# Will this change to a Trainium2 kernel pass its check?

The kernel runs 3 model parts in a row (siglip, confl, internlm) on the 8 cores of one Trainium2 chip. It is written with Tile and Bass and kept as a source tree under src/, which a build step joins into one file. The check builds it, runs it in the instruction-level simulator with the race detector on, and compares the outputs with a reference. The source before the change passes.

## The change

~~~diff
--- a/src/common/attn.py
+++ b/src/common/attn.py
@@ -1,5 +1,5 @@
 from concourse import mybir
-from src.common.order import aps, banks, sems
+from src.common.order import aps, banks, busy, sems
 OP, AF, AX = mybir.AluOpType, mybir.ActivationFunctionType, mybir.AxisListType
 def on_dve(i):
     return i + 1 - (i + 1) // 4
@@ -66,9 +66,10 @@
                 op = nc.vector.tensor_tensor(out, ps[lo:hi, :, 0:dh], part, OP.mult)
             op.then_inc(mo, 1)
     done = {
+        (pv, 2 * len(groups)): aps(PT, v, e.c.ones_b) + banks(e, 4, 5, 6, 7),
         (ss, 8): aps(*tensors["qk"]) + banks(e, 0, 1), (tt, 8): aps(P, e.c.ident_b) + banks(e, 2, 3), (mx, 8): aps(tensors["small"]) + banks(e, 0, 1),
         (pp, 8): aps(P, tensors["small"]) + banks(e, 0, 1), (ev, 6): aps(PT) + banks(e, 2, 3), (ea, 2): aps(PT) + banks(e, 2, 3),
-        (pv, 2 * len(groups)): aps(PT, v) + banks(e, 4, 5, 6, 7), (mo, 6 * len(groups)): aps(tensors["small"], *tensors["send"]) + banks(e, 4, 5, 6, 7),
+        (mo, 6 * len(groups)): aps(tensors["small"], *tensors["send"]) + banks(e, 4, 5, 6, 7),
         **tensors["fill"],
     }
     with e.tc.tile_critical(done=done):
@@ -82,6 +83,7 @@
             turn(i)
             if i + 2 < 8:
                 score(i + 2)
+                busy(e, 7, 2)
             if i >= 1 and (i - 1) % 4 == 3:
                 empty(i - 1)
             if i % 4 != 3:
--- a/src/common/exchange.py
+++ b/src/common/exchange.py
@@ -4,10 +4,10 @@
     def _sem(self):
         self.used += 1
         return self.cc.sems[self.used - 1]
-    def gather(self, every, mine):
+    def gather(self, every, mine, hold=False):
         sem = self._sem()
         inc = self.cc.remote_dma_broadcast_einops(every, mine, remote_sem=sem, repeat="R p f -> S p R f")
-        self.cc.wait_inc(sem, inc, acquire=[every])
+        self.cc.wait_inc(sem, inc, acquire=[every], block_collective=hold)
     def scatter(self, recv, send):
         sem = self._sem()
         inc = self.cc.remote_dma_broadcast_einops(
--- a/src/common/norm.py
+++ b/src/common/norm.py
@@ -5,15 +5,15 @@
     return row.unsqueeze(1).to_broadcast([128, K, W])
 def spread(cols, W):
     return cols.unsqueeze(2).to_broadcast([128, cols.shape[1], W])
-def ln_columns(e, x, xm, K, W, gain, bias, eps, outs, t, bank, used, after, spare=None):
+def ln_columns(e, x, xm, K, W, gain, bias, eps, outs, t, bank, used, after, spare=None, dve_only=False):
     nc, c, A = e.nc, e.c, e.A
     pe, dv, ac = sems(e, "pe", "dv", "ac")
     D, cut = K * 128, K // 2
     half = ((0, cut), (cut, K))
     cen, cb, sq, rs = t.cen[:, 0:K, 0:W], t.cb[:, 0:K, 0:W], t.sq[:, 0:K, 0:W], c.rs[:, 0:W]
     mean, var = A.f32(bank[0], W), A.f32(bank[1], W)
-    on_dve = [2, (K - cut + 1) // 2]
-    on_act = [cut - 2, K - cut - on_dve[1]]
+    on_dve = [cut, K - cut] if dve_only else [2, (K - cut + 1) // 2]
+    on_act = [cut - on_dve[0], K - cut - on_dve[1]]
     nd, na = 5 + sum(on_dve), 4 + sum(on_act)
     done = {
         (pe, 1): aps(c.ones_b, *used["x"]) + banks(e, bank[0]),
@@ -21,9 +21,12 @@
         (dv, 2): aps(*used["x"]) + banks(e, bank[0]),
         (dv, 4 + on_dve[0]): aps(*used["out"][0]), (dv, nd): aps(t.cen, t.cb, c.rs, *used["out"][1], *used["cols"]),
         (ac, 3): aps(t.sq, c.eps) + banks(e, bank[1]),
-        (ac, 3 + on_act[0]): aps(*used["out"][0]), (ac, na - 1): aps(t.cen, t.cb, c.rs, *used["out"][1], *used["cols"]),
         (ac, na): aps(c.scrap),
     }
+    done[(ac, 3)] += aps(t.cen, c.rs)
+    if not dve_only:
+        done[(ac, 3 + on_act[0])] = aps(*used["out"][0])
+        done[(ac, na - 1)] = aps(t.cb, *used["out"][1], *used["cols"])
     if spare is not None:
         done[(pe, 3)] = banks(e, spare)
     with e.tc.tile_critical(done=done):
@@ -53,7 +56,8 @@
             nc.vector.tensor_tensor(cb[:, a:b, :], cen[:, a:b, :], over(rs, b - a, W), OP.mult).then_inc(dv, 1)
             n += 1
             nc.vector.wait_ge(dv, n)
-            nc.scalar.wait_ge(dv, n)
+            if not dve_only:
+                nc.scalar.wait_ge(dv, n)
             for k in range(a, b):
                 o, g, bb = outs[i][:, k - a, :], gain[:, k : k + 1], bias[:, k : k + 1]
                 if k - a < on_dve[i]:
--- a/src/confl/conv.py
+++ b/src/confl/conv.py
@@ -25,8 +25,8 @@
                     for k in range(K):
                         h = (s.hw0, s.hw1)[k // 4][:, k % 4, :]
                         nc.tensor.matmul(ps[:, j, :], lhsT=(s.pw1a, s.pw1b)[k // 4][:, k % 4, m * 128 : (m + 1) * 128], rhs=h, start=k == 0, stop=False)
-                    pick = e.c.ident_b[0:16, m : m + 1].to_broadcast([16, WW])
-                    op = nc.tensor.matmul(ps[:, j, :], lhsT=s.rows2[0:16, :], rhs=pick, start=False, stop=True)
+                    pick = e.c.ident_b[:, m : m + 1].to_broadcast([128, WW])
+                    op = nc.tensor.matmul(ps[:, j, :], lhsT=s.rows2[:], rhs=pick, start=False, stop=True)
                 op.then_inc(pe, 1)
             sig = s.sig[:, 4 * g : 4 * g + 4, :]
             nc.scalar.wait_ge(pe, 2 * g + 1)
@@ -58,7 +58,7 @@
     nc, s = e.nc, e.cf
     nc.gpsimd.tensor_tensor(s.xb[:], s.xa[:, :, PAD : PAD + W], norm.spread(vec(s, "b_pw2"), W), OP.add)
     used = {"x": [s.cv, s.xm], "out": [[s.hn0], [s.hn1]], "cols": [s.cols]}
-    norm.ln_columns(e, s.cv, s.xm, K, W, vec(s, "g_dw"), vec(s, "b_dw"), 1, [s.hn0, s.hn1], s, [4, 5], used, AF.Silu, spare=6)
+    norm.ln_columns(e, s.cv, s.xm, K, W, vec(s, "g_dw"), vec(s, "b_dw"), 1, [s.hn0, s.hn1], s, [4, 5], used, AF.Silu, spare=6, dve_only=True)
     for i, hn in enumerate((s.hn0, s.hn1)):
         nc.scalar.activation(s.us[:, 4 * i : 4 * i + 4, :], hn[:], AF.Silu)
     used = {"src": [s.us], "x": [s.xb], "cols": [], "out": [s.xf], "copy": [s.xm]}
--- a/src/confl/load.py
+++ b/src/confl/load.py
@@ -7,6 +7,7 @@
 def rows(e):
     s, i = e.cf, e.ins
     e.stream.rows(s.rows, [(i["confl_" + n][:], 8, 128) for n in VEC])
+    e.nc.gpsimd.memset(s.rows2[:], 0.0)
     e.stream.rows(s.rows2, [(i["confl_" + n][:], r, 128) for n, r in VEC2])
     e.stream.load(s.rows3, [(s.rows3[0:120, :], i["confl_taps"].rearrange("j (k p) -> (j k) p", p=128))])
     e.stream.load(s.cst, [(s.cst[:, n, :, :], i["confl_" + c].rearrange("(t p) f -> p t f", p=128)) for n, c in enumerate(("cos", "sin"))])
--- a/src/confl/out.py
+++ b/src/confl/out.py
@@ -7,9 +7,13 @@
     s = e.cf
     used = {"x": [s.xf, s.xm], "out": [[s.yT], [s.yT]], "cols": [s.cols]}
     outs = [s.yT[:, 0:4, :], s.yT[:, 4:8, :]]
-    norm.ln_columns(e, s.xf, s.xm, K, W, vec(s, "g_out"), vec(s, "b_out"), 1, outs, s, [1, 2], used, AF.Exp)
+    norm.ln_columns(e, s.xf, s.xm, K, W, vec(s, "g_out"), vec(s, "b_out"), 1, outs, s, [1, 2], used, AF.Sqrt)
+    e.X.gather(s.zall[:], s.yT[:].rearrange("p k t -> p (k t)"), hold=True)
+def turned(e):
+    s = e.cf
     proj.back(e, s.yT, K, W, s.yn, [5], {"src": s.yT, "out": s.yn})
-    e.X.gather(s.yall[:], s.yn[:])
+def gather(e):
+    e.X.gather(e.cf.yall[:], e.cf.yn[:])
 def store(e):
     e.nc.sync.dma_start(out=e.outs[1].rearrange("(r p) f -> p r f", p=64), in_=e.cf.yall[:])
 
--- a/src/confl/plan.py
+++ b/src/confl/plan.py
@@ -64,6 +64,7 @@
     "hw1": (ACT + 25664, [128, 4, WW], BF),
     "yT": (ACT + 31744, [128, K, W], BF),
     "yn": (ACT + 48416, [64, 1024], BF),
-    "yall": (MID, [64, 8, 1024], BF),
+    "zall": (MID, [128, 8, K * W], BF),
+    "yall": (MID + 8192, [64, 8, 1024], BF),
 }
 
--- a/src/internlm/load.py
+++ b/src/internlm/load.py
@@ -1,19 +1,15 @@
+from src.common import consts
 from src.common.stream import blocks
-def gains(e):
-    s = e.il
-    e.stream.load(s.g16, [(s.g16[:, 8 * h : 8 * h + 8], e.ins["internlm_g_a"][1024 * h : 1024 * h + 1024].rearrange("(p j) -> p j", j=8)) for h in range(2)])
-    e.nc.gpsimd.tensor_copy(s.cols[:], s.g16[:])
+def rows(e):
+    e.stream.rows(e.il.rows, [(e.ins["internlm_g_a"][:], 16, 128)])
+def vectors(e):
+    consts.columns(e, 6, e.il.cols, e.il.rows, 16)
 def angles(e):
     s = e.il
     e.stream.whole(*[(t, e.ins["internlm_" + n][:, :].to_broadcast([128, 64])) for n, t in (("cos", s.cos), ("sin", s.sin))])
 def weights_qkv(e):
     s, i = e.il, e.ins
-    parts = []
-    for n, a, w in (("q", 0, 256), ("k", 256, 128), ("v", 384, 128)):
-        for half in range(2):
-            src = i["internlm_w_" + n][1024 * half : 1024 * half + 1024, :].rearrange("(p j) f -> p j f", j=8)
-            parts.append((s.wqkv[:, 8 * half : 8 * half + 8, a : a + w], src))
-    e.stream.load(s.wqkv, parts)
+    e.stream.load(s.wqkv, [(s.wqkv[:, :, a : a + w], blocks(i["internlm_w_" + n])) for n, a, w in (("q", 0, 256), ("k", 256, 128), ("v", 384, 128))])
 def weights_out(e):
     e.stream.whole((e.il.wo, blocks(e.ins["internlm_w_o"])))
 
--- a/src/internlm/plan.py
+++ b/src/internlm/plan.py
@@ -1,18 +1,16 @@
 from src.common.arena import ACT, BF, CONST, F32, KT, MID, W_A, W_B, W_C
-W_B_FREE = MID + 16384
 PLAN = {
-    "g16": (W_A + 49408, [128, 16], BF),
+    "rows": (MID + 11520, [128, 128], BF),
     "cols": (CONST + 5952, [128, 16], F32),
-    "cos": (W_A + 49152, [128, 64], BF),
-    "sin": (W_A + 49280, [128, 64], BF),
+    "cos": (CONST + 1824, [128, 64], BF),
+    "sin": (CONST + 1952, [128, 64], BF),
     "wqkv": (W_A + 32768, [128, 16, 512], BF),
     "wo": (W_C + 16384, [128, 16, 256], BF),
     **{f"KT{c}": (KT + 2048 * c, [128, 8, 128], BF) for c in range(16)},
     **{f"V{c}": (W_A + 8192 * c, [128, 32, 128], BF) for c in range(4)},
-    "xn": (ACT, [64, 2, 1024], BF),
+    "z": (ACT, [128, 8, 128], BF),
+    "sq": (ACT + 2048, [128, 8, 128], BF),
     "small": (ACT + 4096, [128, 128], F32),
-    "hT0": (ACT + 4608, [128, 4, 128], BF),
-    "hT1": (ACT + 5632, [128, 4, 128], BF),
     "qr": (ACT + 8704, [128, 3, 128], F32),
     "t1": (ACT + 10240, [128, 3, 128], F32),
     "t2": (ACT + 11776, [128, 3, 128], F32),
@@ -28,7 +26,7 @@
     "xres": (ACT + 22784, [128, 1024], BF),
     "y2": (ACT + 24832, [128, 256], BF),
     "yall": (W_B + 4096, [128, 8, 256], BF),
-    **{f"w{k}": (W_B_FREE + 1024 * k, [128, 512], BF) for k in range(8)},
-    "tmp": (W_B_FREE + 8192, [128, 2, 512], F32),
+    **{f"w{k}": (W_B + 8192 + 1024 * k, [128, 512], BF) for k in range(8)},
+    "tmp": (MID + 24576, [128, 2, 512], F32),
 }
 
--- a/src/internlm/qkv.py
+++ b/src/internlm/qkv.py
@@ -1,7 +1,6 @@
 from concourse import mybir
-from src.common.order import aps, banks, sems
-from src.internlm.config import EPS
-OP, AF = mybir.AluOpType, mybir.ActivationFunctionType
+from src.common.order import aps, banks, sems, table
+OP, AF, AX = mybir.AluOpType, mybir.ActivationFunctionType, mybir.AxisListType
 def merge(e, blocks):
     nc, s, (dv,) = e.nc, e.il, sems(e, "dv")
     n = len(blocks)
@@ -11,71 +10,57 @@
             nc.vector.tensor_scalar(tmp, s.wqkv[:, 8 + k, :], s.cols[:, 8 + k : 9 + k], None, op0=OP.mult).then_inc(dv, 1)
             nc.vector.wait_ge(dv, 2 * i + 1)
             nc.vector.scalar_tensor_tensor(s.w[k][:], s.wqkv[:, k, :], s.cols[:, k : k + 1], tmp, op0=OP.mult, op1=OP.add).then_inc(dv, 1)
-def norm(e):
-    nc, s, A, y1 = e.nc, e.il, e.A, e.cf.yall
-    pe, dv, ac, po = sems(e, "pe", "dv", "ac", "po")
-    ssq = s.small[0:64, 0:2]
-    xn = s.xn[:].rearrange("p r (f j) -> p r f j", j=8)
-    done = {
-        (ac, 2): aps(y1), (ac, 3): aps(s.hT1, *s.stats) + banks(e, 1), (dv, 3): aps(y1, *s.stats), (dv, 4): aps(s.hT0) + banks(e, 0),
-        (po, 1): aps(e.c.mhalf, *s.stats), (pe, 2): aps(s.xn, e.c.ident_b) + banks(e, 0, 1),
-    }
-    with e.tc.tile_critical(done=done):
-        for r in range(2):
-            nc.scalar.activation(s.xn[:, r, :], y1[:, 6 + r, :], AF.Square, accum_out=ssq[:, r : r + 1]).then_inc(ac, 1)
-        nc.vector.wait_ge(ac, 2)
-        nc.vector.tensor_scalar(ssq, ssq, 1.0 / 1024, EPS, op0=OP.mult, op1=OP.add).then_inc(dv, 1)
-        nc.gpsimd.wait_ge(dv, 1)
-        nc.gpsimd.tensor_tensor(ssq, ssq, e.c.mhalf[0:64, 0:2], OP.pow).then_inc(po, 1)
-        nc.vector.wait_ge(po, 1)
-        for r in range(2):
-            nc.vector.tensor_scalar(s.xn[:, r, :], y1[:, 6 + r, :], ssq[:, r : r + 1], None, op0=OP.mult).then_inc(dv, 1)
-        for i, hT in enumerate((s.hT0, s.hT1)):
-            ps = A.bf(i, 4, 2, 64)
-            for r in range(2):
-                nc.tensor.wait_ge(dv, 2 + r)
-                for k in range(4):
-                    op = nc.tensor.transpose(ps[:, k, r, :], xn[:, r, :, 4 * i + k], e.c.ident_b[0:64, 0:64])
-            op.then_inc(pe, 1)
-        nc.vector.wait_ge(pe, 1)
-        nc.vector.tensor_copy(s.hT0[:], A.bf(0, 4, 128)).then_inc(dv, 1)
-        nc.scalar.wait_ge(pe, 2)
-        nc.scalar.copy(s.hT1[:], A.bf(1, 4, 128)).then_inc(ac, 1)
 def residual(e):
     s = e.il
     for r in range(2):
         e.nc.sync.dma_start(out=s.xres[64 * r : 64 * r + 64, :], in_=e.cf.yall[:, 6 + r, :])
 def qkv(e):
-    nc, s, A = e.nc, e.il, e.A
+    nc, s, A, z = e.nc, e.il, e.A, e.cf.zall
     pe, dv, ac = sems(e, "pe", "dv", "ac")
-    new = s.small[:, 8:10]
+    new, rs = s.small[:, 8:10], s.small[:, 0:1]
     done = {
-        (pe, 3): aps(s.hT0, s.hT1, *s.w, s.qr, e.c.ident_f) + banks(e, 2, 3, 4), (ac, 1): aps(s.vb) + banks(e, 3),
-        (dv, 5): aps(s.qT, s.t2, s.cos, s.sin) + banks(e, 2, 4), (dv, 7): aps(s.qr, s.t1, *s.stats),
+        (pe, 4): aps(s.z, s.sq, *s.w, s.qr, e.c.ones_b, e.c.ident_f) + banks(e, 0, 1, 2, 3), (dv, 1): aps(z),
+        (ac, 3): aps(s.z, s.sq, s.vb, e.c.eps, *s.stats) + banks(e, 1, 2), (ac, 4): aps(e.c.scrap),
+        (dv, 7): aps(s.qT, s.t2, s.cos, s.sin) + banks(e, 0, 3), (dv, 9): aps(s.z, s.qr, s.t1, *s.stats),
     }
     with e.tc.tile_critical(done=done):
-        for bank, a, b in ((2, 0, 384), (3, 384, 512)):
+        nc.vector.tensor_copy(s.z[:].rearrange("p k (r t) -> p k r t", r=2), z[:, 6:8, :].rearrange("p r (k t) -> p k r t", k=8)).then_inc(dv, 1)
+        nc.scalar.wait_ge(dv, 1)
+        nc.scalar.activation(s.sq[:], s.z[:], AF.Square).then_inc(ac, 1)
+        nc.tensor.wait_ge(dv, 1)
+        for bank, a, b in ((0, 0, 384), (2, 0, 0), (1, 384, 512)):
+            if bank == 2:
+                nc.tensor.wait_ge(ac, 1)
             for k in range(8):
-                hT = (s.hT0, s.hT1)[k // 4][:, k % 4, :]
-                op = nc.tensor.matmul(A.f32(bank, b - a), lhsT=hT, rhs=s.w[k][:, a:b], start=k == 0, stop=k == 7)
+                if bank == 2:
+                    op = nc.tensor.matmul(A.f32(2, 1), lhsT=s.sq[:, k, :], rhs=e.c.ones_b[:, 0:1], start=k == 0, stop=k == 7)
+                else:
+                    op = nc.tensor.matmul(A.f32(bank, b - a), lhsT=s.z[:, k, :], rhs=s.w[k][:, a:b], start=k == 0, stop=k == 7)
             op.then_inc(pe, 1)
         nc.scalar.wait_ge(pe, 2)
-        nc.scalar.copy(s.vb[:], A.f32(3, 128)).then_inc(ac, 1)
-        raw = A.f32(2, 3, 2, 64)
+        nc.scalar.activation(rs, A.f32(2, 1), AF.Sqrt, bias=e.c.eps[:, 0:1], scale=1.0 / 1024).then_inc(ac, 1)
+        nc.vector.wait_ge(ac, 2)
+        nc.vector.reciprocal(rs, rs).then_inc(dv, 1)
+        nc.vector.wait_ge(dv, 2)
+        nc.scalar.wait_ge(dv, 2)
+        nc.scalar.wait_ge(pe, 3)
+        nc.scalar.activation(s.vb[:], A.f32(1, 128), AF.Copy, scale=rs).then_inc(ac, 1)
+        table(e, AF.Exp).then_inc(ac, 1)
+        raw = A.f32(0, 6, 64)
         t1, t2, qr = (x[:].rearrange("p n (c f) -> p n c f", c=2) for x in (s.t1, s.t2, s.qr))
-        nc.vector.wait_ge(pe, 1)
-        for t, tab in ((t1, s.cos), (t2, s.sin)):
-            nc.vector.tensor_tensor(t, raw, tab[:].unsqueeze(1).unsqueeze(1).to_broadcast([128, 3, 2, 64]), OP.mult).then_inc(dv, 1)
-        nc.vector.wait_ge(dv, 2)
+        for t, tab in ((s.t1, s.cos), (s.t2, s.sin)):
+            halves, six = t[:].rearrange("p n (c f) -> p (n c) f", c=2), tab[:].unsqueeze(1).to_broadcast([128, 6, 64])
+            nc.vector.scalar_tensor_tensor(halves, raw, rs, six, op0=OP.mult, op1=OP.mult).then_inc(dv, 1)
+        nc.vector.wait_ge(dv, 4)
         nc.vector.tensor_tensor(qr[:, :, 0, :], t1[:, :, 0, :], t2[:, :, 1, :], OP.subtract).then_inc(dv, 1)
         nc.vector.tensor_tensor(qr[:, :, 1, :], t1[:, :, 1, :], t2[:, :, 0, :], OP.add).then_inc(dv, 1)
-        nc.tensor.wait_ge(dv, 4)
+        nc.tensor.wait_ge(dv, 6)
         for g in range(2):
-            op = nc.tensor.transpose(A.f32(4, 2, 128)[:, g, :], s.qr[:, g, :], e.c.ident_f[:])
+            op = nc.tensor.transpose(A.f32(3, 2, 128)[:, g, :], s.qr[:, g, :], e.c.ident_f[:])
         op.then_inc(pe, 1)
-        nc.vector.wait_ge(pe, 3)
-        nc.vector.tensor_copy(s.qT[:], A.f32(4, 2, 128)).then_inc(dv, 1)
+        nc.vector.wait_ge(pe, 4)
+        nc.vector.tensor_copy(s.qT[:], A.f32(3, 2, 128)).then_inc(dv, 1)
         nc.vector.tensor_tensor(s.t1[:, 0:2, :], s.qr[:, 0:2, :], s.qr[:, 2:3, :].to_broadcast([128, 2, 128]), OP.mult).then_inc(dv, 1)
-        nc.vector.wait_ge(dv, 6)
-        nc.vector.tensor_reduce(new, s.t1[:, 0:2, :], axis=mybir.AxisListType.X, op=OP.add).then_inc(dv, 1)
+        nc.vector.wait_ge(dv, 8)
+        nc.vector.tensor_reduce(new, s.t1[:, 0:2, :], axis=AX.X, op=OP.add).then_inc(dv, 1)
 
--- a/src/main.py
+++ b/src/main.py
@@ -22,7 +22,7 @@
     e.A = Arena(nc)
     e.c, e.sg, e.cf = e.A.place_all(consts.PLAN), e.A.place_all(SG_PLAN, "sg_"), e.A.place_all(CF_PLAN, "cf_")
     e.il = e.A.place_all(IL_PLAN, "il_")
-    arrivals = [getattr(s, n) for s in (e.sg, e.cf) for n in ("mixr", "hall0", "hall1", "rall", "recv0", "recv1", "recv2", "yall")] + [e.cf.halo, e.il.mall, e.il.yall]
+    arrivals = [getattr(s, n) for s in (e.sg, e.cf) for n in ("mixr", "hall0", "hall1", "rall", "recv0", "recv1", "recv2", "yall")] + [e.cf.halo, e.cf.zall, e.il.mall, e.il.yall]
     e.il.KT, e.il.V = [getattr(e.il, f"KT{c}") for c in range(16)], [getattr(e.il, f"V{c}") for c in range(4)]
     e.il.w = [getattr(e.il, f"w{k}") for k in range(8)]
     e.il.stats = [e.il.small]
@@ -31,7 +31,7 @@
     e.stream = Stream(e)
     with tc.manual_schedule():
         consts.build(e)
-        with tc.collective(replica_groups=[list(range(8))], shared_outs=[t[:] for t in arrivals], sems=29) as cc:
+        with tc.collective(replica_groups=[list(range(8))], shared_outs=[t[:] for t in arrivals], sems=30) as cc:
             e.X = Exchange(cc)
             run(e)
 
--- a/src/schedule.py
+++ b/src/schedule.py
@@ -5,10 +5,12 @@
 from src.siglip import attn as sg_attn, ffn as sg_ffn, load as sg_load, norm_in, proj as sg_proj, qkv as sg_qkv
 def siglip(e):
     sg_load.first(e)
+    keep_warm(e, 5, 14)
     norm_in.norm_in(e)
     sg_load.vectors(e)
     sg_load.weights(e)
     cf_load.rows(e)
+    il_load.rows(e)
     consts.edges(e)
     cf_load.weights_ffn1(e)
     sg_qkv.qkv(e)
@@ -18,33 +20,36 @@
     keep_warm(e, 6, 3)
     sg_proj.project(e)
     cf_load.vectors(e)
+    il_load.vectors(e)
     cf_load.rotary(e)
     cf_ffn.prepare(e, "f1", e.cf.f1up, 6)
     e.stream.after(e.sg.hall1)
     cf_load.weights_qkv(e)
     cache.load_values(e, range(0, 2))
+    cf_load.diagonals(e, range(0, 1))
     sg_ffn.up(e)
-    cf_load.diagonals(e, range(0, 4))
+    cf_load.diagonals(e, range(1, 2))
     sg_ffn.down(e)
     cf_qkv.prepare(e)
     sg_ffn.total(e)
 def confl(e):
     cf_ffn.norm_first(e)
+    cf_load.diagonals(e, range(2, 5))
     keep_warm(e, 7, 6)
     e.stream.after(e.cf.hall1)
     cf_load.weights_out(e)
-    cf_load.weights_pw1(e, 0)
+    il_load.angles(e)
     cf_ffn.first(e)
-    cf_load.diagonals(e, range(4, 8))
+    cf_load.diagonals(e, range(5, 8))
     keep_warm(e, 6, 8)
     cf_ffn.total(e)
     cf_qkv.halo(e)
     cf_qkv.normed(e)
     keep_warm(e, 7, 8)
     e.stream.after(e.cf.hall1)
+    cf_load.weights_pw1(e, 0)
     cf_load.weights_pw1(e, 1)
     cf_load.weights_pw2(e)
-    cache.load_keys(e, range(0, 8))
     cf_qkv.qkv(e)
     cf_attn.attention(e)
     cf_proj.window(e)
@@ -52,37 +57,39 @@
     cf_proj.project(e)
     e.stream.after(e.cf.mixr)
     cf_load.weights_ffn2(e)
+    cache.load_keys(e, range(0, 8))
+    conv.gate(e)
+    il_load.weights_qkv(e)
     cache.load_keys(e, range(8, 16))
-    conv.gate(e)
-    cache.load_values(e, range(2, 4))
-    il_load.gains(e)
-    il_load.angles(e)
-    il_load.weights_qkv(e)
     cf_ffn.prepare(e, "f2", e.cf.f2up, 0)
     conv.taps(e)
     conv.finish(e)
     e.pid_dve = e.nc.vector.partition_id()
     cf_ffn.norm_second(e)
     cache.turn_keys(e, range(0, 3))
+    e.stream.after(e.cf.hall1)
+    cache.load_values(e, range(2, 4))
     cf_ffn.second(e)
     cache.turn_keys(e, range(3, 7))
     il_qkv.merge(e, range(0, 4))
     cf_ffn.total(e)
-    il_load.weights_out(e)
     cf_out.output(e)
+    cf_out.turned(e)
     sg_ffn.turned(e)
-    cache.turn_keys(e, range(7, 13))
+    cache.turn_keys(e, range(7, 12))
     il_qkv.merge(e, range(4, 8))
 def internlm(e):
-    il_qkv.norm(e)
+    e.stream.after(e.cf.zall)
+    il_load.weights_out(e)
+    il_qkv.qkv(e)
+    cf_out.gather(e)
     sg_ffn.gather(e)
+    cache.turn_keys(e, range(12, 16))
+    il_attn.scores(e)
+    il_attn.mix(e)
     il_qkv.residual(e)
     cf_out.store(e)
     sg_ffn.store(e)
-    il_qkv.qkv(e)
-    cache.turn_keys(e, range(13, 16))
-    il_attn.scores(e)
-    il_attn.mix(e)
     il_out.output(e)
 def run(e):
     siglip(e)
~~~

## Review

The diff moves InternLM tiles to new offsets, adds zall at MID and moves the conformer yall to MID + 8192. Which plan lines in src/siglip place tiles, and at which offsets, so that the bytes of the moved tiles can be compared with their neighbours?

~~~text
$ grep -rnE '(MID|CONST|W_A|W_B|W_C|ACT|KT)( \+ [0-9]+)?, \[|^(MID|CONST|W_A|W_B|W_C|ACT|KT|W_B_FREE)\b' src/siglip
src/siglip/plan.py:4:    "rows": (MID + 8192, [128, 128], BF),
src/siglip/plan.py:5:    "cols": (CONST + 1824, [128, 72], F32),
src/siglip/plan.py:6:    "b16": (CONST + 5920, [128, 9], BF),
src/siglip/plan.py:7:    "wqkv": (W_A, [128, K, 432], BF),
src/siglip/plan.py:8:    "wo": (W_A + 7776, [128, K, 1152], BF),
src/siglip/plan.py:9:    "wup": (W_A + 28512, [128, K, 538], BF),
src/siglip/plan.py:10:    "wdown": (W_A + 38208, [128, 5, 1152], BF),
src/siglip/plan.py:12:    "xn": (ACT + 9216, [128, 4, 1152], BF),
src/siglip/plan.py:13:    "hT": (ACT + 18432, [128, K, 512], BF),
src/siglip/plan.py:14:    "qk": (ACT + 27648, [128, 4, 512], BF),
src/siglip/plan.py:15:    "v": (ACT + 31744, [128, 4, 2, 73], BF),
src/siglip/plan.py:16:    "P": (ACT + 32928, [128, 3, 512], BF),
src/siglip/plan.py:17:    "PT": (ACT + 36000, [128, 2, 4, 512], BF),
src/siglip/plan.py:18:    "small": (ACT + 44192, [128, 80], F32),
src/siglip/plan.py:19:    "mixs": (ACT + 44512, [64, 8, 144], BF),
src/siglip/plan.py:20:    "mixr": (ACT + 46816, [64, 8, 144], BF),
src/siglip/plan.py:21:    "xo": (ACT + 49120, [64, 1152], BF),
src/siglip/plan.py:22:    "mixT": (ACT, [128, K, W], BF),
src/siglip/plan.py:23:    "x1": (ACT + 1152, [128, K, W], F32),
src/siglip/plan.py:24:    "xb": (ACT + 3456, [128, K, W], F32),
src/siglip/plan.py:25:    "rall": (ACT + 5760, [128, 8, W], F32),
src/siglip/plan.py:26:    "sq": (ACT + 8064, [128, K, W], BF),
src/siglip/plan.py:27:    "hall0": (ACT + 9216, [128, 8, 4 * W], BF),
src/siglip/plan.py:28:    "hall1": (ACT + 13312, [128, 8, 5 * W], BF),
src/siglip/plan.py:29:    "h0": (ACT + 18432, [128, 4, W], BF),
src/siglip/plan.py:30:    "h1": (ACT + 18944, [128, 5, W], BF),
src/siglip/plan.py:32:    "xm": (ACT + 24704, [128, K, W], BF),
src/siglip/plan.py:35:    "yT": (ACT + 47264, [128, K, W], BF),
src/siglip/plan.py:36:    "yn": (W_B, [64, 1152], BF),
src/siglip/plan.py:37:    "yall": (ACT + 28672, [64, 8, 1152], BF),
~~~

The list for src/siglip/plan.py shows sg.cols at CONST + 1824 with 72 floats, where the new cos and sin go, and sg.yall from ACT + 28672 across the diff's cf.yT at ACT + 31744. What does the conformer plan in src/confl/plan.py keep in MID, W_B and ACT, beside the new zall and yall?

~~~text
$ cat -n src/confl/plan.py | sed -n '1,70p'
1	from src.common.arena import ACT, BF, CONST, F32, MID, W_A, W_B, W_C
2	from src.confl.config import K, W, WW
3	PLAN = {
4	    "rows": (MID + 8448, [128, 128], BF),
5	    "rows2": (W_C + 22528, [128, 128], BF),
6	    "rows3": (MID + 8704, [128, 128], BF),
7	    "cst": (MID + 8960, [128, 2, 4, 32], BF),
8	    "rep": (MID + 9472, [128, 2, 4, 128], BF),
9	    "cols": (CONST + 2432, [128, 128], F32),
10	    "cols2": (CONST + 2944, [128, 36], F32),
11	    "b16": (CONST + 5664, [128, 128], BF),
12	    "taps": (CONST + 3104, [128, 120], F32),
13	    "cos": (CONST + 3584, [128, 512], BF),
14	    "sin": (CONST + 4608, [128, 512], BF),
15	    "f1up": (W_B, [128, K, 512], BF),
16	    "f1down": (W_B + 8192, [128, 4, 1024], BF),
17	    "wqkv": (W_C, [128, K, 384], BF),
18	    "wo": (W_C + 6144, [128, K, 1024], BF),
19	    "pw1a": (W_A + 16384, [128, 4, 2048], BF),
20	    "pw1b": (W_A + 32768, [128, 4, 2048], BF),
21	    "pw2": (W_B, [128, K, 1024], BF),
22	    "f2up": (W_C, [128, K, 512], BF),
23	    "f2down": (W_C + 8192, [128, 4, 1024], BF),
24	    **{f"diag{k}": (MID + 3840 * k, [128, 15, 128], BF) for k in range(8)},
25	    "xf": (ACT, [128, K, W], F32),
26	    "xb": (ACT + 2048, [128, K, W], F32),
27	    "cen": (ACT + 4096, [128, K, WW], F32),
28	    "sq": (ACT + 6592, [128, K, WW], BF),
29	    "h0": (ACT + 7840, [128, 4, W], BF),
30	    "h1": (ACT + 8352, [128, 4, W], BF),
31	    "hall0": (ACT + 9216, [128, 8, 4 * W], BF),
32	    "hall1": (ACT + 13312, [128, 8, 4 * W], BF),
33	    **{f"hid{m}": (ACT + 22528 + 1024 * m, [128, 512], BF) for m in range(4)},
34	    "rall": (ACT + 18432, [128, 8, W], F32),
35	    "xm": (ACT + 50464 - 32, [128, K, W], BF),
36	    "cb": (ACT + 51456, [128, K, W], BF),
37	    **{f"send{i}": (ACT + 27648 + 3072 * i, [128, 8, 192 if i < 2 else 128], BF) for i in range(3)},
38	    **{f"recv{i}": (ACT + 36864 + 3072 * i, [128, 8, 192 if i < 2 else 128], BF) for i in range(3)},
39	    "hs": (ACT + 17408, [128, K, 14], F32),
40	    "halo": (ACT + 22528, [128, 10, K, 14], F32),
41	    "qraw": (ACT + 27648, [128, 2, 512], BF),
42	    "qk": (ACT + 29696, [128, 2, 512], BF),
43	    "t1": (ACT + 31744, [128, 2, 512], BF),
44	    "t2": (ACT + 36864, [128, 2, 512], BF),
45	    "v": (ACT + 40960, [128, 4, 2, 65], BF),
46	    "P": (ACT + 17856, [128, 3, 512], BF),
47	    "small": (ACT + 20928, [128, 64], F32),
48	    "PT": (ACT + 31744, [128, 2, 4, 526], BF),
49	    "mixs": (ACT + 42016, [78, 8, 128], BF),
50	    "vT": (ACT + 44064, [128, 512], BF),
51	    "mixr": (ACT + 45088, [78, 8, 128], BF),
52	    "mixT": (ACT + 21184, [128, K, WW], BF),
53	    "xw": (ACT + 31744, [128, K, WW], F32),
54	    "xa": (ACT + 34240, [128, K, WW], F32),
55	    "sig": (ACT + 36736, [128, K, WW], F32),
56	    "u": (ACT + 39232, [128, K, WW], BF),
57	    "cv": (ACT + 27648, [128, K, W], F32),
58	    "hn0": (ACT + 29696, [128, 4, W], BF),
59	    "hn1": (ACT + 30208, [128, 4, W], BF),
60	    "us": (ACT + 40480, [128, K, W], BF),
61	    "xaw": (ACT + 22528, [128, K, WW], BF),
62	    "cbw": (ACT + 23776, [128, K, WW], BF),
63	    "hw0": (ACT + 25024, [128, 4, WW], BF),
64	    "hw1": (ACT + 25664, [128, 4, WW], BF),
65	    "yT": (ACT + 31744, [128, K, W], BF),
66	    "yn": (ACT + 48416, [64, 1024], BF),
67	    "yall": (MID, [64, 8, 1024], BF),
68	}
~~~

The conformer plan places eight diag tiles from MID on, rows, cst and rep near MID + 8192, and xm at ACT + 50432. The SigLIP list has cols under the new cos and sin. Where are the SigLIP tiles cols, yT, yn and yall used in src/siglip/ffn.py?

~~~text
$ grep -rnE 'cols|\byT|\.yn|yall|vec\(|AF\.|X\.|x0|e\.stream|def |"(x|xs|hid)' src/siglip/ffn.py
6:def prepare(e):
8:    e.nc.vector.tensor_copy(s.b16[:], s.cols[:, 36:45])
9:    up = s.cols[:, 63:68]
10:    fold.fold(e, s.wup, K, [(0, FF, up, 1.0, up)], s.cols[:, 27:36], s.b16, 5, {"b16": s.b16, "cols": [s.cols]})
11:def up(e):
14:    f.up(e, [s.hall0, s.hall1], s.rall, K, s.wup, FF, s.cols[:, 63:68], AF.Gelu_apprx_tanh, hid, [s.cols])
15:def down(e):
19:def total(e):
21:    f.total(e, [s.recv0, s.recv1, s.recv2], 1.0, s.xb, [s.yT], [s.xb])
22:def turned(e):
24:    proj.back(e, s.yT, K, W, s.yn, [5, 6], {"src": s.yT, "out": s.yn})
25:def gather(e):
26:    e.X.gather(e.sg.yall[:], e.sg.yn[:])
27:def store(e):
28:    e.nc.sync.dma_start(out=e.outs[0].rearrange("(r p) f -> p r f", p=64), in_=e.sg.yall[:])
~~~

Following sg.cols and sg.yT from the SigLIP plan, where does the whole of src/siglip/ffn.py place its reads of sg.cols and sg.yT?

~~~text
$ cat -n src/siglip/ffn.py | sed -n '1,45p'
1	from concourse import mybir
2	from src.common import ffn as f
3	from src.common import fold, proj
4	from src.siglip.config import FF, K, W
5	AF = mybir.ActivationFunctionType
6	def prepare(e):
7	    s = e.sg
8	    e.nc.vector.tensor_copy(s.b16[:], s.cols[:, 36:45])
9	    up = s.cols[:, 63:68]
10	    fold.fold(e, s.wup, K, [(0, FF, up, 1.0, up)], s.cols[:, 27:36], s.b16, 5, {"b16": s.b16, "cols": [s.cols]})
11	def up(e):
12	    s = e.sg
13	    hid = [s.hid0, s.hid1, s.hid2, s.hid3, s.hid4]
14	    f.up(e, [s.hall0, s.hall1], s.rall, K, s.wup, FF, s.cols[:, 63:68], AF.Gelu_apprx_tanh, hid, [s.cols])
15	def down(e):
16	    s = e.sg
17	    hid, recv = [s.hid0, s.hid1, s.hid2, s.hid3, s.hid4], [s.recv0, s.recv1, s.recv2]
18	    f.down(e, hid, FF, s.wdown, [s.send0, s.send1, s.send2], recv)
19	def total(e):
20	    s = e.sg
21	    f.total(e, [s.recv0, s.recv1, s.recv2], 1.0, s.xb, [s.yT], [s.xb])
22	def turned(e):
23	    s = e.sg
24	    proj.back(e, s.yT, K, W, s.yn, [5, 6], {"src": s.yT, "out": s.yn})
25	def gather(e):
26	    e.X.gather(e.sg.yall[:], e.sg.yn[:])
27	def store(e):
28	    e.nc.sync.dma_start(out=e.outs[0].rearrange("(r p) f -> p r f", p=64), in_=e.sg.yall[:])
~~~

The lines of src/siglip/ffn.py put this file's reads of sg.cols in prepare and up (lines 8 to 14), and sg.yT is read by proj.back in line 24. From the diff's attention hunk, which banks do the matrix products use when the new busy products write bank 7?

~~~text
$ cat -n src/common/attn.py | sed -n '4,83p'
4	def on_dve(i):
5	    return i + 1 - (i + 1) // 4
6	def attention(e, name, q, k, v, P, PT, nm, den, send, dh, pad, windows, fill, tensors):
7	    nc, A = e.nc, e.A
8	    ss, tt, mx, pp, ev, ea, pv, mo = sems(e, "ss", "tt", "mx", "pp", "ev", "ea", "pv", "mo")
9	    fl = fill.sem
10	    width = windows[0][4]
11	    groups = sorted({w[0] for w in windows})
12	    per = len(windows) // len(groups)
13	    def score(i):
14	        h, t = divmod(i, 4)
15	        if i >= 2:
16	            nc.tensor.wait_ge(pp, i - 1)
17	        nc.tensor.matmul(A.f32(i % 2, 512), lhsT=q[h][:, t * 128 : (t + 1) * 128], rhs=k[h], start=True, stop=True).then_inc(ss, 1)
18	    def exponent(i):
19	        nc.vector.wait_ge(ss, i + 1)
20	        nc.vector.tensor_reduce(nm[:, i : i + 1], A.f32(i % 2, 512), axis=AX.X, op=OP.max, negate=True).then_inc(mx, 1)
21	        nc.scalar.wait_ge(mx, i + 1)
22	        if i >= 3:
23	            nc.scalar.wait_ge(tt, i - 2)
24	        nc.scalar.activation(P[:, i % 3, :], A.f32(i % 2, 512), AF.Exp, bias=nm[:, i : i + 1]).then_inc(pp, 1)
25	    def turn(i):
26	        nc.tensor.wait_ge(pp, i + 1)
27	        if i >= 2:
28	            nc.tensor.wait_ge(ev, on_dve(i - 2))
29	            nc.tensor.wait_ge(ea, (i - 1) // 4)
30	        pt = A.bf(2 + i % 2, 4, 128)
31	        for kt in range(4):
32	            op = nc.tensor.transpose(pt[:, kt, :], P[:, i % 3, kt * 128 : (kt + 1) * 128], e.c.ident_b[:])
33	        op.then_inc(tt, 1)
34	    def empty(i):
35	        h, t = divmod(i, 4)
36	        dst, src = PT[:, h, :, pad + t * 128 : pad + (t + 1) * 128], A.bf(2 + i % 2, 4, 128)
37	        if i % 4 == 3:
38	            nc.scalar.wait_ge(tt, i + 1)
39	            nc.scalar.copy(dst, src).then_inc(ea, 1)
40	        else:
41	            nc.vector.wait_ge(tt, i + 1)
42	            nc.vector.tensor_copy(dst, src).then_inc(ev, 1)
43	    def mix(h):
44	        nc.tensor.wait_ge(ev, on_dve(4 * h + 3))
45	        nc.tensor.wait_ge(ea, h + 1)
46	        nc.tensor.wait_ge(fl, fill.v_ready)
47	        for n, (bank, part, parts, first, w) in enumerate(windows):
48	            ps = A.f32(bank + len(groups) * h, parts, dh + 1)[0:w, part, :]
49	            for kt in range(4):
50	                op = nc.tensor.matmul(ps, lhsT=PT[:, h, kt, first : first + w], rhs=v[:, kt, h, :], start=kt == 0, stop=kt == 3)
51	            if (n + 1) % per == 0:
52	                op.then_inc(pv, 1)
53	    def finish(h):
54	        for n, bank in enumerate(groups):
55	            g = len(groups) * h + n
56	            parts = windows[n * per][2]
57	            ps, d = A.f32(bank + len(groups) * h, parts, dh + 1)[0:width], den[0:width, g * per : (g + 1) * per]
58	            nc.vector.wait_ge(pv, g + 1)
59	            nc.vector.tensor_scalar(d, ps[:, :, dh], 0.5, None, op0=OP.max).then_inc(mo, 1)
60	            nc.vector.wait_ge(mo, 3 * g + 1)
61	            nc.vector.reciprocal(d, d).then_inc(mo, 1)
62	            nc.vector.wait_ge(mo, 3 * g + 2)
63	            rows = send(h, n)
64	            for j, (lo, hi, out) in enumerate(rows):
65	                part = d[lo:hi].unsqueeze(2).to_broadcast([hi - lo, per, dh])
66	                op = nc.vector.tensor_tensor(out, ps[lo:hi, :, 0:dh], part, OP.mult)
67	            op.then_inc(mo, 1)
68	    done = {
69	        (ss, 8): aps(*tensors["qk"]) + banks(e, 0, 1), (tt, 8): aps(P, e.c.ident_b) + banks(e, 2, 3), (mx, 8): aps(tensors["small"]) + banks(e, 0, 1),
70	        (pp, 8): aps(P, tensors["small"]) + banks(e, 0, 1), (ev, 6): aps(PT) + banks(e, 2, 3), (ea, 2): aps(PT) + banks(e, 2, 3),
71	        (pv, 2 * len(groups)): aps(PT, v) + banks(e, 4, 5, 6, 7), (mo, 6 * len(groups)): aps(tensors["small"], *tensors["send"]) + banks(e, 4, 5, 6, 7),
72	        **tensors["fill"],
73	    }
74	    with e.tc.tile_critical(done=done):
75	        score(0)
76	        score(1)
77	        exponent(0)
78	        for i in range(8):
79	            fill(i)
80	            if i + 1 < 8:
81	                exponent(i + 1)
82	            turn(i)
83	            if i + 2 < 8:
~~~

In the loop that starts at line 78 the diff adds the busy products for i from 0 to 5, just after score(i + 2), and line 79 calls fill(i), whose banks those lines did not show. From the name busy in the diff, how are busy, keep_warm, aps and banks written in src/common/order.py?

~~~text
$ cat -n src/common/order.py | sed -n '1,60p'
1	from concourse import mybir
2	AF = mybir.ActivationFunctionType
3	SEMS = {
4	    "pe": "PE", "ss": "PE scores", "tt": "PE turned", "pv": "PE mixes", "fp": "PE fill",
5	    "dv": "DVE", "mx": "DVE maxima", "ev": "DVE evacuations", "mo": "DVE mixes",
6	    "ac": "ACT", "pp": "ACT exponentials", "ea": "ACT evacuations", "fe": "ACT fill",
7	    "po": "Pool",
8	}
9	def allocate(e):
10	    e.sem = {n: e.tc.alloc_semaphore(n) for n in SEMS}
11	def sems(e, *names):
12	    return [e.sem[n] for n in names]
13	def table(e, func):
14	    return e.nc.scalar.activation(e.c.scrap[:, 1:2], e.c.scrap[:, 0:1], func)
15	def busy(e, bank, n):
16	    ones = e.c.ones_b
17	    for _ in range(n):
18	        op = e.nc.tensor.matmul(e.A.f32(bank, 512), lhsT=ones[:], rhs=ones[:, 0:1].to_broadcast([128, 512]), start=True, stop=True)
19	    return op
20	def keep_warm(e, bank, n):
21	    pe = e.sem["pe"]
22	    with e.tc.tile_critical(done={(pe, 1): [e.c.ones_b[:], *banks(e, bank)]}):
23	        busy(e, bank, n).then_inc(pe, 1)
24	def aps(*tensors):
25	    return [t[:] for t in tensors]
26	def banks(e, *numbers):
27	    return [e.A.bank[b][:] for b in numbers]
~~~

Which banks does the fill of each attention use, so that bank 7 of the busy products can be compared?

~~~text
$ grep -rnE 'fill|windows|A\.(f32|bf)\(|\(7,|, 7\)|keep_warm|^def (gate|taps|finish)|banks\(e, 7' src
src/schedule.py:2:from src.common.order import keep_warm
src/schedule.py:18:    keep_warm(e, 6, 3)
src/schedule.py:33:    keep_warm(e, 7, 6)
src/schedule.py:39:    keep_warm(e, 6, 8)
src/schedule.py:43:    keep_warm(e, 7, 8)
src/schedule.py:51:    keep_warm(e, 7, 6)
src/schedule.py:68:    cache.turn_keys(e, range(3, 7))
src/schedule.py:74:    cache.turn_keys(e, range(7, 13))
src/internlm/attn.py:10:    ps, turned = A.f32(5, 2, B), A.f32(6, 2, B)
src/internlm/attn.py:41:        nc.vector.wait_ge(dv, 7)
src/internlm/attn.py:52:    pt, ps = A.bf(7, 2, B), A.f32(0, 2, B)
src/internlm/attn.py:54:        (pe, 2): aps(s.pb, s.vb, s.pdiag, s.PT, *s.V, e.c.ident_b) + banks(e, 0, 7), (dv, 1): aps(s.PT) + banks(e, 7), (ac, 1): aps(s.mixT) + banks(e, 0),
src/internlm/cache.py:14:            ps = A.bf(bank, 8, 128)
src/internlm/qkv.py:34:            ps = A.bf(i, 4, 2, 64)
src/internlm/qkv.py:41:        nc.vector.tensor_copy(s.hT0[:], A.bf(0, 4, 128)).then_inc(dv, 1)
src/internlm/qkv.py:43:        nc.scalar.copy(s.hT1[:], A.bf(1, 4, 128)).then_inc(ac, 1)
src/internlm/qkv.py:54:        (dv, 5): aps(s.qT, s.t2, s.cos, s.sin) + banks(e, 2, 4), (dv, 7): aps(s.qr, s.t1, *s.stats),
src/internlm/qkv.py:60:                op = nc.tensor.matmul(A.f32(bank, b - a), lhsT=hT, rhs=s.w[k][:, a:b], start=k == 0, stop=k == 7)
src/internlm/qkv.py:63:        nc.scalar.copy(s.vb[:], A.f32(3, 128)).then_inc(ac, 1)
src/internlm/qkv.py:64:        raw = A.f32(2, 3, 2, 64)
src/internlm/qkv.py:74:            op = nc.tensor.transpose(A.f32(4, 2, 128)[:, g, :], s.qr[:, g, :], e.c.ident_f[:])
src/internlm/qkv.py:77:        nc.vector.tensor_copy(s.qT[:], A.f32(4, 2, 128)).then_inc(dv, 1)
src/internlm/out.py:6:    ps = e.A.f32(1, 256)
src/common/proj.py:20:                ps = A.bf(bank[i], b - a, W)
src/common/proj.py:27:            ps = A.f32(bank[n0 + g], size, W)
src/common/proj.py:40:        ps = A.bf(bank + k0 // 8, n, W)
src/common/proj.py:51:            ps = A.bf(bank[g], n, 128)[0:W]
src/common/norm.py:14:    mean, var = A.f32(bank[0], W), A.f32(bank[1], W)
src/common/norm.py:69:    mean, var = A.f32(bank[0], W), A.f32(bank[1], W)
src/common/order.py:4:    "pe": "PE", "ss": "PE scores", "tt": "PE turned", "pv": "PE mixes", "fp": "PE fill",
src/common/order.py:6:    "ac": "ACT", "pp": "ACT exponentials", "ea": "ACT evacuations", "fe": "ACT fill",
src/common/order.py:18:        op = e.nc.tensor.matmul(e.A.f32(bank, 512), lhsT=ones[:], rhs=ones[:, 0:1].to_broadcast([128, 512]), start=True, stop=True)
src/common/order.py:20:def keep_warm(e, bank, n):
src/common/attn.py:6:def attention(e, name, q, k, v, P, PT, nm, den, send, dh, pad, windows, fill, tensors):
src/common/attn.py:9:    fl = fill.sem
src/common/attn.py:10:    width = windows[0][4]
src/common/attn.py:11:    groups = sorted({w[0] for w in windows})
src/common/attn.py:12:    per = len(windows) // len(groups)
src/common/attn.py:17:        nc.tensor.matmul(A.f32(i % 2, 512), lhsT=q[h][:, t * 128 : (t + 1) * 128], rhs=k[h], start=True, stop=True).then_inc(ss, 1)
src/common/attn.py:20:        nc.vector.tensor_reduce(nm[:, i : i + 1], A.f32(i % 2, 512), axis=AX.X, op=OP.max, negate=True).then_inc(mx, 1)
(98 lines in all)
~~~

The last lines show busy writes a whole bank of 512 floats with no semaphore of its own; the fill banks stayed cut off and remain open. The new gather reads cf.yT inside the later sg.yall bytes. Where does the collective library define block_collective, from the diff's exchange hunk?

~~~text
$ grep -rnE 'block_collective|shared_outs|def wait_inc|def remote_dma_broadcast_einops' lib/concourse
(library or docs, not printed)
~~~

The matches point to lib/concourse/tile.py at 607, 655 and 727 to 806 for the executed wait, and to open_sends.py at 656. Is a send's own source ordered before a later arrival over it?

~~~text
$ cat -n lib/concourse/tile.py | sed -n '598,677p'
(library or docs, not printed)
~~~

What does wait_inc with block_collective set do as an executed Pool wait, in lines 727 to 806 of lib/concourse/tile.py, for the held gather of zall in the diff?

~~~text
$ cat -n lib/concourse/tile.py | sed -n '727,806p'
(library or docs, not printed)
~~~

By the library text, without block_collective the marker of a wait on one of the collective's own semaphores (not a kept one) executes nothing itself, and with it Pool executes the wait, which holds this collective's later sends. Hazards: (a) a peer's sg.yall piece over cf.yT while this core still transposes it, guarded before by Pool's pow after arrival of yall; (b) bank 7 with fill; (c) zall over diag. Who reads yT in proj.back?

~~~text
$ cat -n src/common/proj.py | sed -n '34,68p'
34	            nc.vector.wait_ge(pe, n0 + g + 1)
35	            for o in (copy, out):
36	                nc.vector.tensor_tensor(o[:, m0 : m0 + size, :], ps, xb[:, m0 : m0 + size, :], OP.add).then_inc(dv, 1)
37	def turn(nc, c, A, src, K, W, bias, out, bank):
38	    for k0 in range(0, K, 8):
39	        n = min(8, K - k0)
40	        ps = A.bf(bank + k0 // 8, n, W)
41	        for k in range(n):
42	            nc.tensor.transpose(ps[:, k, :], src[:, (k0 + k) * 128 : (k0 + k + 1) * 128], c.ident_b[0:W, 0:W])
43	        nc.vector.tensor_tensor(out[:, k0 : k0 + n, :], ps, bias[:, k0 : k0 + n].unsqueeze(2).to_broadcast([128, n, W]), OP.add)
44	def back(e, src, K, W, out, bank, used):
45	    nc, c, A = e.nc, e.c, e.A
46	    pe, ac = sems(e, "pe", "ac")
47	    groups = [(k, min(8, K - k)) for k in range(0, K, 8)]
48	    done = {(pe, len(groups)): aps(used["src"], c.ident_b) + banks(e, *bank), (ac, len(groups)): aps(used["out"]) + banks(e, *bank)}
49	    with e.tc.tile_critical(done=done):
50	        for g, (k0, n) in enumerate(groups):
51	            ps = A.bf(bank[g], n, 128)[0:W]
52	            for k in range(n):
53	                op = nc.tensor.transpose(ps[:, k, :], src[:, k0 + k, :], c.ident_b[:])
54	            op.then_inc(pe, 1)
55	            nc.scalar.wait_ge(pe, g + 1)
56	            nc.scalar.copy(out[:, k0 * 128 : (k0 + n) * 128], ps.rearrange("p k f -> p (k f)")).then_inc(ac, 1)
~~~

Do the pages on the race detector cover a write arriving from another core against a local access, which decides hazard (a) from the held gather in the diff?

~~~text
$ grep -rnE 'race.*(core|remote|peer)|(remote|peer|cores).*race|vector clock|happens.before' docs
(library or docs, not printed)
~~~

The proj.back lines show PE transposing cf.yT (line 53) and ACT copying the result; the docs grep showed no line that settles the detector across cores. sg.yall spans ACT + 28672 to + 47104, and cf.yT spans + 31744 to + 32768, inside piece 1 (+ 30976 to + 33280). Still open: fill banks beside busy on bank 7, and zall over the diag tiles. Does the check report hazard (a)?

## Verdict

1. The change sends cf.yT itself (hold=True), transposes it afterwards in cf_out.turned, and sends cf.yn and then sg.yn without a held wait.
2. Memory: src/siglip/plan.py:37 puts sg.yall at ACT + 28672, 8 pieces of 2304 bytes. src/confl/plan.py:65 puts cf.yT at ACT + 31744, 1024 bytes, inside piece 1 (from + 30976 to + 33280).
3. Before: il_qkv.norm stood ahead of sg_ffn.gather. Its Pool pow waited for DVE, which waited for ACT squares of cf.yall. So a core sent sg.yn only after every core's cf.yn had arrived, hence after every core had finished transposing cf.yT.
4. Now: norm is gone and the diff's qkv has no Pool instruction. The held wait covers zall only. A peer's zall piece proves its yT was written, not that its transposes (src/common/proj.py:53) or its other sends from yT are done. The wait for cf.yall does not execute (lib/concourse/tile.py, wait_inc), so core 1's sg.yall piece can reach a slower core while that core still reads yT.
5. sg.cols under the new cos and sin: within src/siglip/ffn.py the reads are in prepare and up, before il_load.angles; other files were not searched.
6. Open, weighed lower: the banks of fill beside busy on bank 7; zall arrivals over the diag tiles, likely separated by the exchanges of the second feed-forward; the stream queue order.
7. The risk of step 4 weighs most and likely fires as a data race.

Forecast: data race.

## The check

~~~text
tile_stack_siglip_confl_internlm.py: 36 modules, 1505 lines
E   concourse.bass_interp.WorkerRaceCondition: Worker process crashed during simulation: 1 (exit code 1), 3 (exit code 1), 6 (exit code 1), 8 (exit code 1)
E   Worker 1 raised bass_rust.RaceCondition: Multi-core race on timed_kernel/sg_yall_148: prior op issued by core 0, current op issued by core 1 (detected on core 0)
E   WRITE(timed_kernel/sg_yall_148) without proper synchronization with prior op READ(timed_kernel/cf_yT_224) that updates DMAHOSTGEN1_88 to 112, but this WRITE only waited on DMAHOSTGEN1_88 >= 96. The prior op reads the source of core 0's remote-DMA group 25: 8 of 8 directions arrived; core 0 semaphore 167: arrival value 2, this WRITE is ordered after 0; core 5 semaphore 167: arrival value 8, this WRITE is ordered after 0; core 2 semaphore 167: arrival value 8, this WRITE is ordered after 0; core 6 semaphore 167: arrival value 8, this WRITE is ordered after 0; core 7 semaphore 167: arrival value 10, this WRITE is ordered after 0; core 3 semaphore 167: arrival value 10, this WRITE is ordered after 0; core 1 semaphore 167: arrival value 8, this WRITE is ordered after 16; core 4 semaphore 167: arrival value 10, this WRITE is ordered after 0 (semaphore values counted in increments since the start of the program).
E   Prior Instruction I-3331 :  PL RemoteDMABroadcastHostgenTriggerAnt wait:S[DMAHOSTGEN3_88]>=96 out=[dt.bfloat16@timed_kernel/cf_zall_226_set:[[4096, 128], [1, 4096]]] in=[dt.bfloat16@timed_kernel/cf_yT_224_set:[[512, 128], [1, 512]]] contiguous_bytes=1024 remote_sem=167 remote_sem_name=collective_24_88 local_sem_update=SyncUpdate(sync_type='semaphore', id=176, ant_name='DMAHOSTGEN1_88', update_mode='sem-add-imm', update_value=16, update_reg=None) src_stride_d=0 src_stride_i=262144 src_stride_j=0 dst_stride_s=1024 dst_stride_i=262144 dst_stride_j=0 dim_i=128 dim_j=1 dst_shared=False cce=0 cce_dtype=0 replica_group_size=8 port_peer_only=False  layer=timed_kernel
E   Current Instruction I-3515 :  PL RemoteDMABroadcastHostgenTriggerAnt wait:S[SP_sequencer_88]>=4 out=[dt.bfloat16@timed_kernel/sg_yall_148_set:[[9216, 64], [1, 9216]]] in=[dt.bfloat16@timed_kernel/sg_yn_147_set:[[1152, 64], [1, 1152]]] contiguous_bytes=2304 remote_sem=169 remote_sem_name=collective_26_88 local_sem_update=SyncUpdate(sync_type='semaphore', id=179, ant_name='DMAHOSTGEN3_88', update_mode='sem-add-imm', update_value=16, update_reg=None) src_stride_d=0 src_stride_i=262144 src_stride_j=0 dst_stride_s=2304 dst_stride_i=262144 dst_stride_j=0 dim_i=64 dim_j=1 dst_shared=False cce=0 cce_dtype=0 replica_group_size=8 port_peer_only=False  layer=timed_kernel
E   Prior READ AP: PhysicalAccessPattern(ap=[[512, 128], [1, 512]], offset=0, dtype=dt.bfloat16, dynamic_ap_info=None, memref='timed_kernel/cf_yT_224', memsetref='timed_kernel/cf_yT_224_set', shape_register=None, bass_ap=None)
E   Current WRITE AP: PhysicalAccessPattern(ap=[[9216, 64], [1, 1152]], offset=1152, dtype=dt.bfloat16, dynamic_ap_info=None, memref='timed_kernel/sg_yall_148', memsetref='timed_kernel/sg_yall_148_set', shape_register=None, bass_ap=None)
E   Shadow view of prior READ:1424
E   Shadow view of current WRITE:3090
E   Prior Instruction Traceback:
E     File "test_sim_stack_siglip_confl_internlm.py", line 1161, in test_tile_stack_siglip_confl_internlm
E       _rtest()
E     File "test_sim_stack_siglip_confl_internlm.py", line 867, in test_tile_stack_siglip_confl_internlm
E       _ret = tile_stack_siglip_confl_internlm_kernel(tc, ins, outs)
E     File "src/main.py:36, in tile_stack_siglip_confl_internlm_kernel
E       schedule__run(e)
E     File "src/schedule.py:96, in schedule__run
E       schedule__confl(e)
E     File "src/schedule.py:76, in schedule__confl
E       confl_out__output(e)
E     File "src/confl/out.py:11, in confl_out__output
E       e.X.gather(s.zall[:], s.yT[:].rearrange("p k t -> p (k t)"), hold=True)
E     File "src/common/exchange.py:9, in gather
E       inc = self.cc.remote_dma_broadcast_einops(every, mine, remote_sem=sem, repeat="R p f -> S p R f")
E     File "concourse/tile.py", line 989, in remote_dma_broadcast_einops
E     File "concourse/bass.py", line 830, in remote_dma_broadcast_einops
E   Current Instruction Traceback:
E     File "test_sim_stack_siglip_confl_internlm.py", line 1161, in test_tile_stack_siglip_confl_internlm
E       _rtest()
E     File "test_sim_stack_siglip_confl_internlm.py", line 867, in test_tile_stack_siglip_confl_internlm
E       _ret = tile_stack_siglip_confl_internlm_kernel(tc, ins, outs)
E     File "src/main.py:36, in tile_stack_siglip_confl_internlm_kernel
E       schedule__run(e)
E     File "src/schedule.py:97, in schedule__run
E       schedule__internlm(e)
E     File "src/schedule.py:86, in schedule__internlm
E       siglip_ffn__gather(e)
E     File "src/siglip/ffn.py:26, in siglip_ffn__gather
...
E       trigger = self.tc.nc.gpsimd.remote_dma_broadcast_einops(
E     File "concourse/bass.py", line 830, in remote_dma_broadcast_einops
E   (The other workers' errors are in this exception's `raised`, and on stderr.)
1 failed
~~~

## Finding the cause

Core 1's write of its sg.yall piece is not ordered after the read of cf.yT by core 0's zall send; the forecast named a data race. In the conformer plan ACT + 27648 to + 28672, just below sg.yall, is used by send0, qraw and cv. Does any InternLM tile, in the changed plan, lie on those bytes?

~~~text
$ grep -rnE ACT src/internlm/plan.py
1:from src.common.arena import ACT, BF, CONST, F32, KT, MID, W_A, W_B, W_C
11:    "z": (ACT, [128, 8, 128], BF),
12:    "sq": (ACT + 2048, [128, 8, 128], BF),
13:    "small": (ACT + 4096, [128, 128], F32),
14:    "qr": (ACT + 8704, [128, 3, 128], F32),
15:    "t1": (ACT + 10240, [128, 3, 128], F32),
16:    "t2": (ACT + 11776, [128, 3, 128], F32),
17:    "vb": (ACT + 13824, [128, 128], BF),
18:    "qT": (ACT + 14080, [128, 2, 128], BF),
19:    "st": (ACT + 14592, [128, 2, 128], F32),
20:    "pf": (ACT + 15616, [128, 2, 128], F32),
21:    "pb": (ACT + 16640, [128, 2, 128], BF),
22:    "PT": (ACT + 17152, [128, 2, 128], BF),
23:    "pdiag": (ACT + 17664, [128, 2, 128], BF),
24:    "mixT": (ACT + 18176, [128, 256], BF),
25:    "mall": (ACT + 18688, [128, 8, 256], BF),
26:    "xres": (ACT + 22784, [128, 1024], BF),
27:    "y2": (ACT + 24832, [128, 256], BF),
~~~

Which SigLIP tiles of src/siglip/plan.py, among the lines that the first list left out, lie near ACT + 27648?

~~~text
$ cat -n src/siglip/plan.py | sed -n '1,40p'
1	from src.common.arena import ACT, BF, CONST, F32, MID, W_A, W_B
2	from src.siglip.config import K, W
3	PLAN = {
4	    "rows": (MID + 8192, [128, 128], BF),
5	    "cols": (CONST + 1824, [128, 72], F32),
6	    "b16": (CONST + 5920, [128, 9], BF),
7	    "wqkv": (W_A, [128, K, 432], BF),
8	    "wo": (W_A + 7776, [128, K, 1152], BF),
9	    "wup": (W_A + 28512, [128, K, 538], BF),
10	    "wdown": (W_A + 38208, [128, 5, 1152], BF),
11	    **{f"xin{t}": (ACT + 2304 * t, [128, 1152], BF) for t in range(4)},
12	    "xn": (ACT + 9216, [128, 4, 1152], BF),
13	    "hT": (ACT + 18432, [128, K, 512], BF),
14	    "qk": (ACT + 27648, [128, 4, 512], BF),
15	    "v": (ACT + 31744, [128, 4, 2, 73], BF),
16	    "P": (ACT + 32928, [128, 3, 512], BF),
17	    "PT": (ACT + 36000, [128, 2, 4, 512], BF),
18	    "small": (ACT + 44192, [128, 80], F32),
19	    "mixs": (ACT + 44512, [64, 8, 144], BF),
20	    "mixr": (ACT + 46816, [64, 8, 144], BF),
21	    "xo": (ACT + 49120, [64, 1152], BF),
22	    "mixT": (ACT, [128, K, W], BF),
23	    "x1": (ACT + 1152, [128, K, W], F32),
24	    "xb": (ACT + 3456, [128, K, W], F32),
25	    "rall": (ACT + 5760, [128, 8, W], F32),
26	    "sq": (ACT + 8064, [128, K, W], BF),
27	    "hall0": (ACT + 9216, [128, 8, 4 * W], BF),
28	    "hall1": (ACT + 13312, [128, 8, 5 * W], BF),
29	    "h0": (ACT + 18432, [128, 4, W], BF),
30	    "h1": (ACT + 18944, [128, 5, W], BF),
31	    **{f"hid{m}": (ACT + 19584 + 1024 * m, [128, 512], BF) for m in range(5)},
32	    "xm": (ACT + 24704, [128, K, W], BF),
33	    **{f"send{i}": (ACT + 27648 + 3072 * i, [128, 8, 192], BF) for i in range(3)},
34	    **{f"recv{i}": (ACT + 36864 + 3072 * i, [128, 8, 192], BF) for i in range(3)},
35	    "yT": (ACT + 47264, [128, K, W], BF),
36	    "yn": (W_B, [64, 1152], BF),
37	    "yall": (ACT + 28672, [64, 8, 1152], BF),
38	}
~~~

Where are send0 and cv of the conformer, which share ACT + 27648, used, so that their last uses can be placed before cf_out.output?

~~~text
$ grep -rnE 'send0|\bcv\b|qraw|yT\b' src/confl
src/confl/plan.py:41:    "qraw": (ACT + 27648, [128, 2, 512], BF),
src/confl/plan.py:57:    "cv": (ACT + 27648, [128, K, W], F32),
src/confl/plan.py:65:    "yT": (ACT + 31744, [128, K, W], BF),
src/confl/conv.py:43:    done = {(pe, 2): aps(*s.diag, s.u) + banks(e, 6, 7), (ac, 3): aps(s.cv, e.c.scrap) + banks(e, 6, 7), (dv, 2): aps(s.cv, s.xm)}
src/confl/conv.py:52:            cv = s.cv[:, 4 * g : 4 * g + 4, :]
src/confl/conv.py:54:            nc.scalar.copy(cv, ps).then_inc(ac, 1)
src/confl/conv.py:56:            nc.vector.tensor_copy(s.xm[:, 4 * g : 4 * g + 4, :], cv).then_inc(dv, 1)
src/confl/conv.py:60:    used = {"x": [s.cv, s.xm], "out": [[s.hn0], [s.hn1]], "cols": [s.cols]}
src/confl/conv.py:61:    norm.ln_columns(e, s.cv, s.xm, K, W, vec(s, "g_dw"), vec(s, "b_dw"), 1, [s.hn0, s.hn1], s, [4, 5], used, AF.Silu, spare=6, dve_only=True)
src/confl/ffn.py:25:    f.down(e, hid, FF, down, [s.send0, s.send1, s.send2], [s.recv0, s.recv1, s.recv2])
src/confl/ffn.py:30:    y = e.sg.yT
src/confl/qkv.py:28:    order = ((1, "b_k", 1.0, s.qraw[:, 1, :]), (0, "b_q", SCALE, s.qraw[:, 0, :]), (2, "b_vln", 1.0, s.vT[:]))
src/confl/qkv.py:30:        (pe, 5): aps(s.wqkv, s.hall0, s.hall1, e.c.rotT, s.qraw) + banks(e, 3, 4, 5, 6, 7), (ac, 3): aps(s.qraw, s.vT, s.cols2) + banks(e, 3, 4, 5),
src/confl/qkv.py:31:        (dv, 9): aps(s.rall, s.qraw, s.t1, s.t2, s.cos, s.sin, s.qk) + banks(e, 3, 4, 5, 6, 7),
src/confl/qkv.py:49:            nc.tensor.matmul(A.f32(6 + n, 512), lhsT=e.c.rotT[:], rhs=s.qraw[:, i, :], start=True, stop=True).then_inc(pe, 1)
src/confl/qkv.py:51:            nc.vector.tensor_tensor(s.t1[:, i, :], s.qraw[:, i, :], s.cos[:], OP.mult).then_inc(dv, 1)
src/confl/out.py:8:    used = {"x": [s.xf, s.xm], "out": [[s.yT], [s.yT]], "cols": [s.cols]}
src/confl/out.py:9:    outs = [s.yT[:, 0:4, :], s.yT[:, 4:8, :]]
src/confl/out.py:11:    e.X.gather(s.zall[:], s.yT[:].rearrange("p k t -> p (k t)"), hold=True)
src/confl/out.py:14:    proj.back(e, s.yT, K, W, s.yn, [5], {"src": s.yT, "out": s.yn})
~~~

By the lists, send0, qraw and cv of the conformer and qk and send0 of SigLIP start at ACT + 27648 before the end of the stack, and the InternLM tiles end at ACT + 25344. The uses of cv shown are in conv.py. This patch asks whether the stack passes with cf.yT at ACT + 27648, outside sg.yall.

The check names core 1's write of sg.yall on core 0 against core 0's zall send, which reads cf.yT. src/siglip/plan.py:37 puts sg.yall from ACT + 28672 on partitions 0 to 63; src/confl/plan.py puts cf.yT at ACT + 31744, with its partitions 0 to 63 inside piece 1. The change made cf.yT the source of the zall gather (src/confl/out.py:11). The held wait counts what core 1 received, not whether core 0's send has been read out toward the other cores, and the later gather of cf.yall has no executed wait. The old il_qkv.norm, whose Pool pow needed cf.yall, stood between and is gone. Core 1 therefore sends sg.yn while core 0 may still read cf.yT by DMA, or by the transposes of cf_out.turned. With cf.yT below sg.yall, the two no longer share bytes.

~~~diff
--- a/src/confl/plan.py
+++ b/src/confl/plan.py
@@ -62,7 +62,7 @@
     "cbw": (ACT + 23776, [128, K, WW], BF),
     "hw0": (ACT + 25024, [128, 4, WW], BF),
     "hw1": (ACT + 25664, [128, 4, WW], BF),
-    "yT": (ACT + 31744, [128, K, W], BF),
+    "yT": (ACT + 27648, [128, K, W], BF),
     "yn": (ACT + 48416, [64, 1024], BF),
     "zall": (MID, [128, 8, K * W], BF),
     "yall": (MID + 8192, [64, 8, 1024], BF),
~~~

The reported race likely disappears, since cf.yT then ends at ACT + 28672, where sg.yall begins, and no InternLM tile lies there. The check likely passes. The remaining risk is a race further on.

~~~text
tile_stack_siglip_confl_internlm.py: 36 modules, 1505 lines
Relative error of output 0 in the simulator: 3.685e-03
Relative error of output 1 in the simulator: 5.438e-03
Relative error of output 2 in the simulator: 6.663e-03
1 passed
~~~

## Why

The change makes cf.yT the source of the zall gather (src/confl/out.py) and removes il_qkv.norm, whose Pool pow depended on the arrived cf.yall and stood ahead of sg_ffn.gather. At ACT + 31744 cf.yT lay, in partitions 0 to 63, inside sg.yall. The check raised RaceCondition: core 1's sg.yall write on core 0 was ordered after core 1's own arrivals on semaphore 167, but not after core 0's zall send had read cf.yT. With cf.yT moved to ACT + 27648, ending where sg.yall begins, the check passed. The runs do not isolate the new send from the lost Pool wait, nor show whether the transposes would also race. In these runs core 1's write into sg.yall failed over the source of the zall send, and held where cf.yT was no send's source and the Pool pow stood between, or lay outside sg.yall.

Read before the verdict: src/confl/plan.py:1-70, src/siglip/ffn.py:1-45, src/common/attn.py:4-83, src/common/order.py:1-60, lib/concourse/tile.py:598-677, lib/concourse/tile.py:727-806, src/common/proj.py:34-68.
